# Will this change to a Trainium2 kernel pass its check?

The kernel runs 3 model parts in a row (bertl, mixerl, mpt1b) on the 8 cores of one Trainium2 chip. It is written with Tile and Bass and kept as a source tree under src/, which a build step joins into one file. The check builds it, runs it in the instruction-level simulator with the race detector on, and compares the outputs with a reference. The source before the change passes.

## The change

~~~diff
--- a/src/schedule.py
+++ b/src/schedule.py
@@ -113,8 +113,8 @@
         channels.norm(k)
 def third_link(k):
     a = k.a
-    outs = [a[n][:] for n in ("alln0", "alln1", *(f"mrp{j}" for j in range(6)), *(f"rp{j}" for j in range(6, 10)))]
-    with Link(k, "channels", 12, outs) as link:
+    outs = ("alln0", "alln1", *(f"mrp{j}" for j in range(6)), *(f"rp{j}" for j in range(6, 10)), "palln")
+    with Link(k, "channels", 13, [a[n][:] for n in outs]) as link:
         channels.flip(k)
         for c in range(2):
             link.gather(a[f"alln{c}"][:], a["n1T"][:, c], "R p k t -> S p R k t", hold=True)
@@ -139,13 +139,13 @@
                 rows.add_up(k, "B", [6, 7, 8, 9])
         channels.begin(k, 0, [0, 1, 2])
         channels.finish(k, 0, [3], lambda made: mpt1b_rows.norm(k, made))
+        mpt1b_rows.flip(k)
+        link.gather(a["palln"][:], a["pnT"][:], "R p k t -> S p R k t", hold=True)
 def fourth_link(k):
     a = k.a
     every = [k.every[0][768:1280, :], k.every[1][:, :], k.every[2][:, :]]
-    with Link(k, "mpt", 19, [a[n][:] for n in ("palln", *(f"prp{i}" for i in range(8)))] + every) as link:
-        mpt1b_rows.flip(k)
-        link.gather(a["palln"][:], a["pnT"][:], "R p k t -> S p R k t", hold=True)
-        rows.second_norm(k, "B")
+    rows.second_norm(k, "B")
+    with Link(k, "mpt", 18, [a[f"prp{i}"][:] for i in range(8)] + every) as link:
         warm(k, 16, 0)
         for m in range(8):
             k.stream.drip()
~~~

## Review

The diff moves the palln gather and mpt1b_rows.flip from the "mpt" Link into the end of the "channels" Link and takes rows.second_norm out of the "mpt" Link. Starting from the hunks at lines 113 to 151 of src/schedule.py: what surrounds third_link and fourth_link, and what runs between the two Link blocks?

~~~text
$ cat -n src/schedule.py | sed -n '100,178p'
100	        link.scatter(a["ht"][:], a["h"][:], "R (j q) (S c) -> S (R q) j c", S=8, q=16)
101	        for m in range(2, 4):
102	            up(k, "wu", "allxB", "hidB", m, "bertl")
103	        warm(k, 4, 0)
104	        for j in (6, 7):
105	            down(k, "wd", "hidB", j - 6, f"part{j}")
106	        warm(k, 14, 0)
107	        tokens.up(k)
108	        tokens.down(k)
109	        link.scatter(a["ot"][:], a["o2"][:], "R (S q) j c -> S (j q) (R c)", S=8, q=16)
110	        for j in (8, 9):
111	            down(k, "wd", "hidB", j - 6, f"part{j}")
112	        warm(k, 12, 0)
113	        channels.norm(k)
114	def third_link(k):
115	    a = k.a
116	    outs = [a[n][:] for n in ("alln0", "alln1", *(f"mrp{j}" for j in range(6)), *(f"rp{j}" for j in range(6, 10)))]
117	    with Link(k, "channels", 12, outs) as link:
118	        channels.flip(k)
119	        for c in range(2):
120	            link.gather(a[f"alln{c}"][:], a["n1T"][:, c], "R p k t -> S p R k t", hold=True)
121	        channels.keep(k)
122	        warm(k, 26, 0)
123	        for j in range(6, 10):
124	            send_part(k, link, f"rp{j}", f"part{j}")
125	        mpt1b_loads.down(k)
126	        folds = iter(range(16))
127	        for m in range(4):
128	            up(k, "cwu", "alln0", "mhid0", m, "mixerl")
129	            mpt1b_rows.fold(k, next(folds))
130	        for j in range(6):
131	            down(k, "cwd", f"mhid{j // 3}", j % 3, f"mpart{j}")
132	            send_part(k, link, f"mrp{j}", f"mpart{j}")
133	            for _ in range(3 if j < 4 else 0):
134	                mpt1b_rows.fold(k, next(folds))
135	            copy_out(k, 0, j)
136	            for m in {0: (0, 1), 1: (2,), 2: (3,)}.get(j, ()):
137	                up(k, "cwu", "alln1", "mhid1", m, "mixerl")
138	            if j == 2:
139	                rows.add_up(k, "B", [6, 7, 8, 9])
140	        channels.begin(k, 0, [0, 1, 2])
141	        channels.finish(k, 0, [3], lambda made: mpt1b_rows.norm(k, made))
142	def fourth_link(k):
143	    a = k.a
144	    every = [k.every[0][768:1280, :], k.every[1][:, :], k.every[2][:, :]]
145	    with Link(k, "mpt", 19, [a[n][:] for n in ("palln", *(f"prp{i}" for i in range(8)))] + every) as link:
146	        mpt1b_rows.flip(k)
147	        link.gather(a["palln"][:], a["pnT"][:], "R p k t -> S p R k t", hold=True)
148	        rows.second_norm(k, "B")
149	        warm(k, 16, 0)
150	        for m in range(8):
151	            k.stream.drip()
152	            mlp.up(k, a[f"pwu{m // 4}"], a["palln"], a["phid"], m, None, 0, wm=m % 4)
153	            if m == 1:
154	                channels.finish(k, 1, [4, 5])
155	                rows_out(k, link, 0, 6, 10, a["y0B"][:])
156	                rows_out(k, link, 1, 0, 6, a["y1"][:])
157	        copies = iter([*((0, j) for j in range(6, 10)), *((1, j) for j in range(6))])
158	        for i, (g, n) in enumerate(PIECES):
159	            for _ in range(2 if i < 5 else 0):
160	                copy_out(k, *next(copies))
161	            mlp.down(k, a[f"pwd{n}"], a["phid"], g, a[f"ppart{i}"])
162	            link.scatter(a[f"prp{i}"][:], a[f"ppart{i}"][:], "R (S x) n -> S (R x) n", S=8)
163	            if i >= LAG:
164	                finish_piece(k, link, i - LAG)
165	        for i in range(len(PIECES) - LAG, len(PIECES)):
166	            finish_piece(k, link, i)
167	def y2_rows(k, g, cols):
168	    return (t[128 * g : 128 * g + 128, cols].rearrange("(j r q) c -> j r q c", r=8, q=8) for t in (k.every[2], k.outs[2]))
169	def finish_piece(k, link, i):
170	    g, n = PIECES[i]
171	    mpt1b_rows.finish(k, i)
172	    dst, out = y2_rows(k, g, slice(512 * n, 512 * n + 512))
173	    mine = k.a[f"y2_{i}"]
174	    home.send(k, link, lambda r: dst[:, r], mine[:], own=[(out[j, 0], mine[8 * j : 8 * j + 8, :]) for j in range(2)])
175	    if n >= 2:
176	        src, out = y2_rows(k, g, slice(0, 1536) if n == 2 else slice(1536, 2048))
177	        with k.tc.If(k.pid == 0):
178	            for j in range(2):
~~~

Those lines showed that fourth_link ran flip, gather and second_norm inside its own Link, with nothing between the blocks. The Link count and held gathers are the first question. Following Link, mpt1b_rows and the tiles of the diff: where are Link, palln, pnT, prp and second_norm defined or used?

~~~text
$ grep -rnE 'class Link|Link\(|palln|pnT|second_norm|hold=|def flip|"prp|prp\{|n1T|def fold|def norm|_link\b' src
src/mpt1b/rows.py:6:def norm(k, made):
src/mpt1b/rows.py:14:def flip(k):
src/mpt1b/rows.py:24:            dst = a["pnT"][:, 4 * half : 4 * half + 4, :]
src/mpt1b/rows.py:28:            s.ends(e, a["pnT"], a.pairs[2])
src/mpt1b/rows.py:30:def fold(k, i):
src/mpt1b/rows.py:47:        full = s.pe.mark(nc.tensor.matmul(bank, lhsT=a["s16"][:], rhs=a[f"prp{i}"][:], start=False, stop=True))
src/mpt1b/rows.py:51:        s.ends(full, a["ident"], a["y1"], a["s16"], a[f"prp{i}"])
src/mpt1b/plan.py:3:    "palln": (127488, (128, 8, 8, 32), BF, 4, 5),
src/mpt1b/plan.py:8:    "pnT": (119296, (128, 8, 32), BF, 5, 5),
src/mpt1b/plan.py:15:    PLAN[f"prp{_i}"] = (100864 + 1024 * _i, (128, 512), BF, 5, 5)
src/bertl/inproj.py:3:def flip_tile(k, j, dve=True):
src/bertl/rows.py:63:def norm_b(k):
src/bertl/rows.py:67:def flip_b(k):
src/bertl/rows.py:103:def second_norm(k, g):
src/bertl/rows.py:110:    with Section(k, "second_norm" + g) as s:
src/schedule.py:35:        first_link(k)
src/schedule.py:36:        second_link(k)
src/schedule.py:37:        third_link(k)
src/schedule.py:38:        fourth_link(k)
src/schedule.py:58:def first_link(k):
src/schedule.py:60:    with Link(k, "attention", 4, [a[n][:] for n in ("recvA", "recvB", "allxA0", "allxA1")]) as link:
src/schedule.py:72:            link.gather(a[f"allxA{c}"][:], a["x1TA"][:, c], "R p k t -> S p R k t", hold=c == 0)
src/schedule.py:73:def second_link(k):
src/schedule.py:76:    with Link(k, "tokens", 10, [*outs, k.every[0][0:768, :]]) as link:
src/schedule.py:97:        rows.second_norm(k, "A")
src/schedule.py:114:def third_link(k):
src/schedule.py:117:    with Link(k, "channels", 12, outs) as link:
src/schedule.py:120:            link.gather(a[f"alln{c}"][:], a["n1T"][:, c], "R p k t -> S p R k t", hold=True)
src/schedule.py:142:def fourth_link(k):
src/schedule.py:145:    with Link(k, "mpt", 19, [a[n][:] for n in ("palln", *(f"prp{i}" for i in range(8)))] + every) as link:
src/schedule.py:147:        link.gather(a["palln"][:], a["pnT"][:], "R p k t -> S p R k t", hold=True)
src/schedule.py:148:        rows.second_norm(k, "B")
src/schedule.py:152:            mlp.up(k, a[f"pwu{m // 4}"], a["palln"], a["phid"], m, None, 0, wm=m % 4)
src/schedule.py:162:            link.scatter(a[f"prp{i}"][:], a[f"ppart{i}"][:], "R (S x) n -> S (R x) n", S=8)
src/common/flip.py:2:def flip_rows(k, src, rows, pair, out, cols, gain, bias, *after):
src/common/exchange.py:2:class Link:
src/common/exchange.py:20:    def scatter(self, out, in_, pattern, hold=False, **sizes):
src/common/exchange.py:22:    def gather(self, out, in_, pattern, hold=False, **sizes):
src/mixerl/tokens.py:5:def norm(k):
src/mixerl/plan.py:17:    "n1T": (206848, (128, 2, 8, 48), BF, 3, 4),
(44 lines in all)
~~~

The grep put Link at src/common/exchange.py line 2, flip at src/mpt1b/rows.py line 14, and gave palln bytes from 127488 and pnT from 119296 with last fields 4, 5 and 5, 5. From Link in the diff: what does its count decide, and what does hold do?

~~~text
$ cat -n src/common/exchange.py | sed -n '1,60p'
1	from src.common import layout
2	class Link:
3	    def __init__(self, k, name, sends, outs):
4	        self.k, self.name, self.n = k, name, 0
5	        self.guard = k.tc.collective(replica_groups=layout.GROUPS, shared_outs=outs, sems=sends)
6	    def __enter__(self):
7	        self.cc = self.guard.__enter__()
8	        self.k.link = self
9	        return self
10	    def __exit__(self, *exc):
11	        assert exc[0] or self.n == len(self.cc.sems), (self.name, self.n)
12	        return self.guard.__exit__(*exc)
13	    def take(self):
14	        self.n += 1
15	        return self.cc.sems[self.n - 1]
16	    def _send(self, out, in_, hold, **word):
17	        sem = self.take()
18	        inc = self.cc.remote_dma_broadcast_einops(out, in_, remote_sem=sem, **word)
19	        self.cc.wait_inc(sem, inc, acquire=[out], block_collective=hold)
20	    def scatter(self, out, in_, pattern, hold=False, **sizes):
21	        self._send(out, in_, hold, rearrange=pattern, sizes=sizes or None)
22	    def gather(self, out, in_, pattern, hold=False, **sizes):
23	        self._send(out, in_, hold, repeat=pattern, sizes=sizes or None)
~~~

From the same grep, flip at src/mpt1b/rows.py line 14 writes pnT, whose plan fields are 5, 5, and the diff moves it into the third Link. Which engines, PSUM banks and pairs does flip use?

~~~text
$ cat -n src/mpt1b/rows.py | sed -n '1,60p'
1	from src.common import norms
2	from src.common.ctx import ACT, ALU
3	from src.common.section import Section
4	from src.mixerl.config import COL
5	from src.mpt1b.config import EPS, PIECES
6	def norm(k, made):
7	    a, s = k.a, k.s
8	    x, ln = a["y1"], a["ln6"]
9	    marks = [norms.half_stats(k, ln, n, x[:64, n * 512 : (n + 1) * 512], made[n]) for n in range(2)]
10	    mean, r, m = norms.rstd(k, ln, 64, EPS, *marks)
11	    m = norms.center(k, s.dve, a["pn"][:64], x[:64], mean, r, m)
12	    s.ends(m, ln, a["pn"])
13	    return m
14	def flip(k):
15	    nc, a = k.nc, k.a
16	    with Section(k, "mpt_flip") as s:
17	        for half in range(2):
18	            bank = a.pairs[2][:, half, :256]
19	            for n in range(4):
20	                f = (4 * half + n) * 128
21	                mm = nc.tensor.matmul(bank[:, n * 64 : (n + 1) * 64], lhsT=a["pn"][:64, f : f + 128], rhs=a["ident"][:64, :64], start=True, stop=True)
22	            full = s.pe.mark(mm)
23	            src = bank.rearrange("p (f t two) -> p f t two", f=4, two=2)[:, :, :, 1]
24	            dst = a["pnT"][:, 4 * half : 4 * half + 4, :]
25	            line = s.dve if half else s.act
26	            line.wait(full)
27	            e = line.mark(nc.vector.tensor_copy(out=dst, in_=src) if half else nc.scalar.copy(out=dst, in_=src))
28	            s.ends(e, a["pnT"], a.pairs[2])
29	        s.ends(full, a["pn"], a["ident"])
30	def fold(k, i):
31	    nc, a = k.nc, k.a
32	    h, f = i // 8, i % 8
33	    w, tmp = a[f"pwu{h}"], a[f"fold{i % 2}"]
34	    g0, g1 = (a["cols1"][:, COL["g_m"] + j : COL["g_m"] + j + 1] for j in (f, f + 8))
35	    with Section(k, f"fold{i}") as s:
36	        m = s.act.mark(nc.scalar.activation(out=tmp[:], in_=w[:, f + 8, :], func=ACT.Copy, scale=g1))
37	        s.dve.wait(m)
38	        m = s.dve.mark(nc.vector.scalar_tensor_tensor(out=w[:, f, :], in0=w[:, f, :], scalar=g0, in1=tmp[:], op0=ALU.mult, op1=ALU.add))
39	        s.ends(m, w, tmp, a["cols1"])
40	def finish(k, i):
41	    nc, a = k.nc, k.a
42	    g, n = PIECES[i]
43	    with Section(k, f"finish_p{i}") as s:
44	        bank = a.bank(4 + i % 4)[:16]
45	        odd = a["ident"][:64, 32 * g : 32 * g + 32].rearrange("p (x two) -> p x two", two=2)[:, :, 1]
46	        nc.tensor.matmul(bank, lhsT=odd, rhs=a["y1"][:64, n % 2 * 512 : n % 2 * 512 + 512], start=True, stop=False)
47	        full = s.pe.mark(nc.tensor.matmul(bank, lhsT=a["s16"][:], rhs=a[f"prp{i}"][:], start=False, stop=True))
48	        line = s.dve if i % 2 else s.act
49	        line.wait(full)
50	        e = line.mark((nc.vector.tensor_copy if i % 2 else nc.scalar.copy)(out=a[f"y2_{i}"][:], in_=bank))
51	        s.ends(full, a["ident"], a["y1"], a["s16"], a[f"prp{i}"])
52	        s.ends(e, a[f"y2_{i}"], a.pairs[2 + i % 4 // 2])
~~~

The same grep put second_norm at src/bertl/rows.py line 103; the diff moves it ahead of the fourth Link and behind the flip and gather. Which tiles, engines and waits does it use?

~~~text
$ cat -n src/bertl/rows.py | sed -n '60,125p'
60	        m = _project(k, "B")[1]
61	        k.s.ends(m, k.a.pairs[S["B"][3]])
62	        _flip(k, "A", normed)
63	def norm_b(k):
64	    with Section(k, "norm_b"):
65	        m = _norm(k, "B", [None, None])[1]
66	        k.s.ends(m, k.a["nrmB"], k.a.pairs[S["B"][3]])
67	def flip_b(k):
68	    with Section(k, "flip_b"):
69	        _flip(k, "B", [])
70	def keep(k, g):
71	    a = k.a
72	    rows = GROUPS[g][1]
73	    sn, tn, i, _ = S[g]
74	    mean, r = a[f"ln{i}"][:rows, 12:13], a[f"ln{i}"][:rows, 16:17]
75	    x, t = a[sn][:rows], a[tn][:rows]
76	    with Section(k, "keep" + g) as s:
77	        m = norms.affine(k, s.dve, x, t, x, mean, r, a["r_ga"][:rows], a["r_bab"][:rows])
78	        if g == "A":
79	            s.act.wait(m)
80	            hi = s.act.mark(k.nc.scalar.copy(out=a["hi"][:], in_=x))
81	            s.dve.wait(hi)
82	            m = s.dve.mark(k.nc.vector.tensor_tensor(out=a["lo"][:], in0=x, in1=a["hi"][:], op=ALU.subtract))
83	            s.ends(m, a["hi"], a["lo"])
84	        s.ends(m, a[sn], a[tn], a[f"ln{i}"], a["r_ga"], a["r_bab"])
85	def add_up(k, g, js, residual=False):
86	    nc, a = k.nc, k.a
87	    tiles, rows = GROUPS[g]
88	    pair = SUMS
89	    first = [] if g == "B" else [(a["ident"][:rows, :rows], "hi"), (a["ident"][:rows, :rows], "lo")]
90	    parts = (first if residual else []) + [(a["sel" + g][:, j - tiles[0], :], f"rp{j}") for j in js]
91	    with Section(k, "add_up" + g) as s:
92	        for n in range(2):
93	            c, bank = slice(n * 512, (n + 1) * 512), a.pairs[pair][:rows, n, :]
94	            for lhsT, src in parts:
95	                start = src == ("hi" if g == "A" else f"rp{tiles[0]}")
96	                mm = nc.tensor.matmul(bank, lhsT=lhsT, rhs=a[src][:, c], start=start, stop=src == f"rp{tiles[-1]}")
97	        m = s.pe.mark(mm)
98	        s.ends(m, a.pairs[pair], *(a[src] for _, src in parts))
99	        if js:
100	            s.ends(m, a["sel" + g])
101	        if residual:
102	            s.ends(m, a["ident"])
103	def second_norm(k, g):
104	    nc, a = k.nc, k.a
105	    rows = GROUPS[g][1]
106	    sn, tn, i, _ = S[g]
107	    pair = SUMS
108	    ln = a[f"ln{2 + i}"]
109	    y0 = a["y0" + g]
110	    with Section(k, "second_norm" + g) as s:
111	        marks = []
112	        for n in range(2):
113	            src = a.pairs[pair][:rows, n, :]
114	            if g == "B":
115	                x = a[sn][:rows, n * 512 : (n + 1) * 512]
116	                s.dve.wait(s.dve.mark(nc.vector.tensor_tensor(out=x, in0=src, in1=x, op=ALU.add)))
117	                src = x
118	            marks.append(norms.half_stats(k, ln, n, src))
119	        mean, r, m = norms.rstd(k, ln, rows, EPS, *marks)
120	        src = a.pairs[pair][:rows].rearrange("p n c -> p (n c)") if g == "A" else a[sn][:rows]
121	        m = norms.affine(k, s.dve, y0[:], a[tn][:rows], src, mean, r, a["r_gm"][:rows], a["r_bm"][:rows], m)
122	        s.ends(m, a.pairs[pair], ln, a[tn], y0, a["r_gm"], a["r_bm"], *([a[sn]] if g == "B" else []))
~~~

The Link passes its count to sems and asserts it at exit; the third block lists 2 gathers, 4 rp and 6 mrp sends, plus 1, so 13. Open hazards: palln's earlier bytes at remote arrival, pnT's neighbours at 119296, bank order on pair 2 against SUMS, and the held gather. Which tiles lie around both ranges, and what is SUMS?

~~~text
$ grep -rnE 'SUMS =|\(1[0-3][0-9]{4}( \+ [^,]*)?, \(|^PLAN|PLAN\[|PLAN\b.*import|import.*PLAN|stage|phase' src
src/mpt1b/plan.py:2:PLAN = {
src/mpt1b/plan.py:3:    "palln": (127488, (128, 8, 8, 32), BF, 4, 5),
src/mpt1b/plan.py:4:    "fold0": (137728, (128, 512), F32, 4, 4),
src/mpt1b/plan.py:5:    "fold1": (139776, (128, 512), F32, 4, 4),
src/mpt1b/plan.py:7:    "pn": (117248, (96, 1024), BF, 5, 5),
src/mpt1b/plan.py:8:    "pnT": (119296, (128, 8, 32), BF, 5, 5),
src/mpt1b/plan.py:11:    PLAN[f"pwd{_i}"] = (_at, (128, 8, 512), BF, 4, 5)
src/mpt1b/plan.py:13:    PLAN[f"pwu{_i}"] = (150016 + 16384 * _i, (128, 16, 512), BF, 2, 5)
src/mpt1b/plan.py:15:    PLAN[f"prp{_i}"] = (100864 + 1024 * _i, (128, 512), BF, 5, 5)
src/mpt1b/plan.py:16:    PLAN[f"ppart{_i}"] = (109056 + 1024 * _i, (128, 512), BF, 5, 5)
src/mpt1b/plan.py:17:    PLAN[f"y2_{_i}"] = (67584 + 1024 * _i, (16, 512), BF, 5, 5)
src/bertl/rows.py:7:SUMS = 3
src/bertl/plan.py:2:PLAN = {
src/bertl/plan.py:16:    "allxB": (100864, (128, 8, 8, 64), BF, 1, 3),
src/bertl/plan.py:17:    "xT0": (129536, (128, 8, 640), BF, 0, 0),
src/bertl/plan.py:18:    "xT1": (139776, (128, 8, 640), BF, 0, 0),
src/bertl/plan.py:19:    "s": (133632, (128, 1024), F32, 1, 2),
src/bertl/plan.py:20:    "t": (137728, (128, 1024), F32, 1, 3),
src/bertl/plan.py:48:    PLAN["r_" + _n] = (67584 + 2048 * _i, (96, 1024), BF, 0, 4 if _n in ("gm", "bm") else 2)
src/bertl/plan.py:50:    PLAN[f"p{_i}"] = (109056 + 2048 * _i, (128, 2, 512), BF, 1, 1)
src/bertl/plan.py:51:PLAN["ls"] = (117248, (128, 512), F32, 1, 1)
src/bertl/plan.py:52:PLAN["rec"] = (119296, (128, 512), F32, 1, 1)
src/bertl/plan.py:54:    PLAN[f"x{_j}"] = (109056 + 2048 * _j, (128, 1024), BF, 0, 0)
src/bertl/plan.py:56:    PLAN[f"part{_j}"] = (109056 + 2048 * _j, (128, 1024), BF, 2, 3)
src/bertl/plan.py:57:    PLAN[f"rp{_j}"] = (121344 + 2048 * _j, (128, 1024), BF, 1, 3)
src/bertl/plan.py:59:    PLAN[f"part{6 + _j}"] = (43008 + 2048 * _j, (128, 1024), BF, 3, 4)
src/bertl/plan.py:60:    PLAN[f"rp{6 + _j}"] = (100864 + 2048 * _j, (128, 1024), BF, 4, 4)
src/common/arena.py:25:            assert last < first2 or last2 < first, f"{name} [{lo}, {hi}) and {name2} [{lo2}, {hi2}) share bytes in one phase"
src/common/plan.py:2:PLAN = {
src/common/plan.py:14:    PLAN[f"ln{_i}"] = (3616 + 96 * _i, (128, 24), F32, 0, 5)
src/mixerl/plan.py:2:PLAN = {
src/mixerl/plan.py:20:    "mhid0": (109056, (128, 4, 3, 128), BF, 4, 4),
src/mixerl/plan.py:21:    "mhid1": (112128, (128, 4, 3, 128), BF, 4, 4),
src/mixerl/plan.py:25:    PLAN[f"mpart{_j}"] = (115200 + 2048 * _j, (128, 1024), BF, 4, 4)
src/mixerl/plan.py:26:    PLAN[f"mrp{_j}"] = (_at, (128, 1024), BF, 3, 4)
~~~

The Link hands its outs to k.tc.collective and passes hold as block_collective with acquire on the out tile. From those names in src/common/exchange.py lines 5, 18 and 19: where does lib define them?

~~~text
$ grep -rnE 'block_collective|shared_outs|def collective|class .*Collective|def wait_inc|def remote_dma_broadcast_einops' lib/concourse
(library or docs, not printed)
~~~

The grep showed SUMS is 3, rp3 and rp4 (last phase 3) under palln, and mpart2 (phase 4) starting at pnT's 119296; in lib it pointed to lib/concourse/tile.py lines 603 to 746. From src/common/arena.py line 25 in that result: how are phases and slots realised?

~~~text
$ cat -n src/common/arena.py | sed -n '1,75p'
1	from src.common.ctx import BF, F32
2	BASE = 16512
3	SIZE = 212800
4	BYTES = {BF: 2, F32: 4}
5	def plan_of(layers):
6	    plan = {}
7	    for rows in layers:
8	        for name, row in rows.items():
9	            assert name not in plan, name
10	            plan[name] = row
11	    return plan
12	def check(plan):
13	    spans = []
14	    for name, (off, shape, dt, first, last) in plan.items():
15	        size = BYTES[dt]
16	        for n in shape[1:]:
17	            size *= n
18	        assert off % 32 == 0 and off + size <= SIZE, (name, off, size)
19	        spans.append((off, off + size, first, last, name))
20	    spans.sort()
21	    for i, (lo, hi, first, last, name) in enumerate(spans):
22	        for lo2, hi2, first2, last2, name2 in spans[i + 1 :]:
23	            if lo2 >= hi:
24	                break
25	            assert last < first2 or last2 < first, f"{name} [{lo}, {hi}) and {name2} [{lo2}, {hi2}) share bytes in one phase"
26	class Arena:
27	    def __init__(self, nc, plan):
28	        check(plan)
29	        self.nc, self.plan, self.placed = nc, plan, {}
30	        self.pairs = [nc.alloc_psum_tensor(f"pair{i}", [128, 2, 512], F32) for i in range(4)]
31	    def __getitem__(self, name):
32	        if name not in self.placed:
33	            off, shape, dt, _, _ = self.plan[name]
34	            self.placed[name] = self.nc.alloc_sbuf_tensor_at(name, list(shape), dt, offset=BASE + off)
35	        return self.placed[name]
36	    def bank(self, i):
37	        return self.pairs[i // 2][:, i % 2, :]
~~~

The grep pointed to lib/concourse/tile.py line 603 for the collective's context and lines 727 to 746 for wait_inc. The palln hazard turns on these: what orders the gather and the fourth Link on Pool?

~~~text
$ cat -n lib/concourse/tile.py | sed -n '603,682p'
(library or docs, not printed)
~~~

The arena places tensors at fixed addresses and checks phases without slots; the lib page said that a collective's ready signal and transfers, and those of later collectives on the same barrier semaphores, stay in program order on the Pool queue. It did not show how shared_outs are guarded locally. Ordering of rp3, rp4 and mpart2 against palln and pnT depends on Section, imported at src/mpt1b/rows.py line 3: what do ends and mark give Tile?

~~~text
$ cat -n src/common/section.py | sed -n '1,75p'
1	class Line:
2	    def __init__(self, section, eng, sem):
3	        self.section, self.eng, self.sem, self.n, self.seen = section, eng, sem, 0, {}
4	    def mark(self, inst):
5	        inst.then_inc(self.sem, 1)
6	        self.n += 1
7	        return self, self.n
8	    def wait(self, *marks):
9	        for m in marks:
10	            if isinstance(m, list):
11	                self.wait(*m)
12	            elif m is not None and m[0].section is self.section and self.seen.get(m[0], 0) < m[1]:
13	                self.eng.wait_ge(m[0].sem, m[1])
14	                self.seen[m[0]] = m[1]
15	    def last(self):
16	        return (self, self.n) if self.n else None
17	class Sems:
18	    def __init__(self, tc):
19	        names = ("pe", "act", "dve", "pool")
20	        self.sets = [{n: tc.alloc_semaphore(f"{n}_{i}") for n in names} for i in range(3)]
21	        self.turn = 0
22	    def take(self):
23	        self.turn += 1
24	        return self.sets[self.turn % len(self.sets)]
25	class Section:
26	    def __init__(self, k, name):
27	        self.k, self.name = k, name
28	    def __enter__(self):
29	        nc, sems = self.k.nc, self.k.sems.take()
30	        self.pe = Line(self, nc.tensor, sems["pe"])
31	        self.act = Line(self, nc.scalar, sems["act"])
32	        self.dve = Line(self, nc.vector, sems["dve"])
33	        self.pool = Line(self, nc.gpsimd, sems["pool"])
34	        self.done = {}
35	        self.k.s = self
36	        self.guard = self.k.tc.tile_critical(name=self.name, done=self.done)
37	        self.guard.__enter__()
38	        return self
39	    def ends(self, mark, *tensors):
40	        if mark[0].section is self:
41	            self.done.setdefault((mark[0].sem, mark[1]), []).extend(t[:] for t in tensors)
42	    def __exit__(self, *exc):
43	        if exc[0] is None:
44	            for line in (self.pe, self.act, self.dve, self.pool):
45	                if line.n:
46	                    self.done.setdefault((line.sem, line.n), [])
47	        return self.guard.__exit__(*exc)
~~~

Section passes done marks per tensor to tile_critical and rotates three semaphore sets by Section order, which the diff keeps (flip, then second_norm). Open are the guard on palln's bytes at the third ready signal and slot reuse by 18 later sends. At lib/concourse/tile.py lines 692 to 746, from the earlier grep: what do shared_outs, acquire and block_collective wait for?

~~~text
$ cat -n lib/concourse/tile.py | sed -n '683,762p'
(library or docs, not printed)
~~~

The lib lines showed that a wait_inc with block_collective=True executes as a Pool wait, but not the local guard of shared_outs. Starting from rp3, rp4 and Link's count: where are rp tiles read (add_up), what are the _at offsets of mrp and pwd, who uses k.link, and how large is the slot ring?

~~~text
$ grep -rnE 'add_up\(|\brp\{|"rp3"|"rp4"|xT[01{]|\.link\b|link\.take|\b_at\b|TileContext\(|collective_sem|def rows_out|def send_part|home\.send|link\.scatter|warm\(k, [0-9]+, 0\):|def warm' src
src/mpt1b/plan.py:10:for _i, _at in enumerate((187904, 196096, 51200, 59392)):
src/mpt1b/plan.py:11:    PLAN[f"pwd{_i}"] = (_at, (128, 8, 512), BF, 4, 5)
src/bertl/inproj.py:5:    x, out = a[f"x{j}"], a[f"xT{j // 5}"]
src/bertl/inproj.py:36:            mm = nc.tensor.matmul(bank, lhsT=a[w][:, n, :], rhs=a[f"xT{b}"][:, n, c0 : c0 + 320], start=n == 0, stop=n == 7)
src/bertl/inproj.py:60:                lhsT = a[f"xT{b}"][:, f, (t0 + t) * 128 : (t0 + t + 1) * 128]
src/bertl/rows.py:85:def add_up(k, g, js, residual=False):
src/bertl/rows.py:90:    parts = (first if residual else []) + [(a["sel" + g][:, j - tiles[0], :], f"rp{j}") for j in js]
src/bertl/rows.py:95:                start = src == ("hi" if g == "A" else f"rp{tiles[0]}")
src/bertl/rows.py:96:                mm = nc.tensor.matmul(bank, lhsT=lhsT, rhs=a[src][:, c], start=start, stop=src == f"rp{tiles[-1]}")
src/bertl/plan.py:17:    "xT0": (129536, (128, 8, 640), BF, 0, 0),
src/bertl/plan.py:18:    "xT1": (139776, (128, 8, 640), BF, 0, 0),
src/bertl/plan.py:57:    PLAN[f"rp{_j}"] = (121344 + 2048 * _j, (128, 1024), BF, 1, 3)
src/bertl/plan.py:60:    PLAN[f"rp{6 + _j}"] = (100864 + 2048 * _j, (128, 1024), BF, 4, 4)
src/bertl/attention.py:50:        names += ["xT0", "xT1", "ident", "wq", "wk", "wv", "vecs0", "cols0", "q0", "q1", "k0", "k1", "v", "bv", "nm", "part", "ls", "rec"]
src/schedule.py:46:def send_part(k, link, dst, src):
src/schedule.py:47:    link.scatter(k.a[dst][:], k.a[src][:], "R (S q) n -> S (R q) n", S=8)
src/schedule.py:48:def rows_out(k, link, i, first, last, src):
src/schedule.py:50:    home.send(k, link, lambda r: dst[:, r], src)
src/schedule.py:64:        link.scatter(a["recvA"][:], a["mixA"][:], "R p S t -> S p R t")
src/schedule.py:66:        link.scatter(a["recvB"][:], a["mixB"][:], "R p S t -> S p R t")
src/schedule.py:75:    outs = [a[n][:] for n in ("allxB", *(f"rp{j}" for j in range(6)), "ht", "ot")]
src/schedule.py:88:            send_part(k, link, f"rp{j}", f"part{j}")
src/schedule.py:94:        rows.add_up(k, "A", [0, 1, 2, 3, 4], residual=True)
src/schedule.py:96:        rows.add_up(k, "A", [5])
src/schedule.py:100:        link.scatter(a["ht"][:], a["h"][:], "R (j q) (S c) -> S (R q) j c", S=8, q=16)
src/schedule.py:109:        link.scatter(a["ot"][:], a["o2"][:], "R (S q) j c -> S (j q) (R c)", S=8, q=16)
src/schedule.py:116:    outs = [a[n][:] for n in ("alln0", "alln1", *(f"mrp{j}" for j in range(6)), *(f"rp{j}" for j in range(6, 10)))]
src/schedule.py:124:            send_part(k, link, f"rp{j}", f"part{j}")
src/schedule.py:139:                rows.add_up(k, "B", [6, 7, 8, 9])
src/schedule.py:162:            link.scatter(a[f"prp{i}"][:], a[f"ppart{i}"][:], "R (S x) n -> S (R x) n", S=8)
src/schedule.py:174:    home.send(k, link, lambda r: dst[:, r], mine[:], own=[(out[j, 0], mine[8 * j : 8 * j + 8, :]) for j in range(2)])
src/common/warm.py:2:def warm(k, n, pair):
src/common/home.py:6:    sem, total = link.take(), 0
src/common/exchange.py:8:        self.k.link = self
src/mixerl/plan.py:24:for _j, _at in enumerate((67584, 69632, 71680, 77824, 133632, 135680)):
src/mixerl/plan.py:26:    PLAN[f"mrp{_j}"] = (_at, (128, 1024), BF, 3, 4)
src/mixerl/channels.py:33:def add_up(k, part, tiles):
src/mixerl/channels.py:46:        s.ends(add_up(k, part, tiles)[1], k.a.pairs[PARTS[part][2]])
src/mixerl/channels.py:51:        made, marks = add_up(k, part, tiles), []
~~~

The grep answered for rp3 and rp4: their reader is rows.add_up, run for A at src/schedule.py line 94, before third_link; mrp4 and mrp5 sit at 133632 and 135680. It did not show the slot ring's size or k.link users beyond exchange.py line 8. The local guard of shared_outs remains unread. Does the changed kernel pass with these two points open?

## Verdict

1. The change sends palln in the third Link instead of the fourth. Flip, gather and second_norm keep their order; the fourth ready signal moves behind them.
2. Counts: exchange.py line 11 asserts them. Third: 2 gathers + 4 rp + 6 mrp + 1 = 13. Fourth loses one of 19, so 18. This point is closed.
3. palln bytes: 127488 + 8*8*32*2 = 131584. The third ready signal now frees them instead of the fourth. arena.py line 25 refuses phase 4 sharers, since palln is already 4 to 5. Printed earlier tenants include rp3 (127488), rp4 (129536) and xT0 (129536, phase 0). rp3 and rp4 are read at schedule.py line 94, before third_link; rows.py line 98 reports the end to Tile. This risk weighs most. That the ready signal waits for local readers of shared_outs was not read, so this remains open, likely safe.
4. pnT (119296) overlies mpart2 (115200 + 2*2048). Flip followed mpart2's send before and still does; Tile's wait for that send was not read, likely unchanged.
5. PSUM: flip uses pair 2, second_norm SUMS = 3, in unchanged order. Section turns also stay unchanged.
6. Pool: palln's held wait now precedes the fourth ready signal. Cores reach the gather through the third Link's sends, so no cycle was seen. The ring's size is open.
7. No hazard read fires.

Forecast: passes.

## The check

~~~text
tile_stack_bertl_mixerl_mpt1b.py: 33 modules, 1257 lines
Relative error of output 0 in the simulator: 3.111e-03
Relative error of output 1 in the simulator: 4.729e-03
Relative error of output 2 in the simulator: 5.478e-03
1 passed
~~~

## What the pass rests on

The check passed with three outputs compared. The grep lines put mpart5 at 115200 + 2048*5 = 125440, ending at 127488 where palln begins. That disjoint placement is the candidate guard, since palln may now land during the third Link. Following palln to src/mpt1b/plan.py line 3: which tiles of phase 5 would an offset of 125440 meet?

~~~text
$ cat -n src/mpt1b/plan.py | sed -n '1,20p'
1	from src.common.ctx import BF, F32
2	PLAN = {
3	    "palln": (127488, (128, 8, 8, 32), BF, 4, 5),
4	    "fold0": (137728, (128, 512), F32, 4, 4),
5	    "fold1": (139776, (128, 512), F32, 4, 4),
6	    "phid": (96768, (128, 8, 2, 128), BF, 5, 5),
7	    "pn": (117248, (96, 1024), BF, 5, 5),
8	    "pnT": (119296, (128, 8, 32), BF, 5, 5),
9	}
10	for _i, _at in enumerate((187904, 196096, 51200, 59392)):
11	    PLAN[f"pwd{_i}"] = (_at, (128, 8, 512), BF, 4, 5)
12	for _i in range(2):
13	    PLAN[f"pwu{_i}"] = (150016 + 16384 * _i, (128, 16, 512), BF, 2, 5)
14	for _i in range(8):
15	    PLAN[f"prp{_i}"] = (100864 + 1024 * _i, (128, 512), BF, 5, 5)
16	    PLAN[f"ppart{_i}"] = (109056 + 1024 * _i, (128, 512), BF, 5, 5)
17	    PLAN[f"y2_{_i}"] = (67584 + 1024 * _i, (16, 512), BF, 5, 5)
~~~

The earlier grep listed src/mixerl/channels.py line 33 for add_up and line 51 in the function that the third Link calls as finish. The question is whether a peer's palln can arrive before this core's mpart5 is sent. From those names: which mrp tiles do begin and finish of part 0 read before mpt1b_rows.norm?

~~~text
$ cat -n src/mixerl/channels.py | sed -n '1,75p'
1	from src.common import norms
2	from src.common.ctx import ALU
3	from src.common.flip import flip_rows
4	from src.common.section import Section
5	from src.mixerl.config import COL, EPS
6	PARTS = ((range(0, 4), slice(0, 64), 2), (range(4, 6), slice(64, 96), 2))
7	def norm(k):
8	    nc, a = k.nc, k.a
9	    ln = a["ln5"]
10	    with Section(k, "channel_norm") as s:
11	        marks = []
12	        for n in range(2):
13	            c = slice(n * 512, (n + 1) * 512)
14	            m = s.dve.mark(nc.vector.tensor_tensor(out=a["x1m"][:, c], in0=a["ot"][:, c], in1=a["y0A"][:, c], op=ALU.add))
15	            marks.append(norms.half_stats(k, ln, n, a["x1m"][:, c], m))
16	        mean, r, m = norms.rstd(k, ln, 96, EPS, *marks)
17	        for n in range(2):
18	            c = slice(n * 512, (n + 1) * 512)
19	            m = norms.center(k, s.dve, a["n1"][:, c], a["x1m"][:, c], mean, r, m)
20	        s.ends(m, a["x1m"], a["ot"], a["y0A"], ln, a["n1"])
21	def flip(k):
22	    a = k.a
23	    with Section(k, "flip_c") as s:
24	        marks = flip_rows(k, a["n1"][:], 96, 3, lambda f: a["n1T"][:, :, f, :], a["cols1"], COL["g_c0"], COL["b_c0"])
25	        for m in marks:
26	            s.ends(m, a["n1T"], a.pairs[3], a["cols1"])
27	        s.ends(s.pe.last(), a["n1"], a["ident"])
28	def keep(k):
29	    a = k.a
30	    with Section(k, "keep_m") as s:
31	        m = s.dve.mark(k.nc.vector.tensor_tensor(out=a["x1m"][:], in0=a["x1m"][:], in1=a["r_bcd"][:], op=ALU.add))
32	        s.ends(m, a["x1m"], a["r_bcd"])
33	def add_up(k, part, tiles):
34	    nc, a, s = k.nc, k.a, k.s
35	    every, rows, pair = PARTS[part]
36	    marks = []
37	    for n in range(2):
38	        for j in tiles:
39	            bank, rhs = a.pairs[pair][rows, n, :], a[f"mrp{j}"][:, n * 512 : (n + 1) * 512]
40	            mm = nc.tensor.matmul(bank, lhsT=a["selA"][:, j, rows], rhs=rhs, start=j == every[0], stop=j == every[-1])
41	        marks.append(s.pe.mark(mm))
42	    s.ends(marks[1], a["selA"], *(a[f"mrp{j}"] for j in tiles))
43	    return marks
44	def begin(k, part, tiles):
45	    with Section(k, f"begin_m{part}") as s:
46	        s.ends(add_up(k, part, tiles)[1], k.a.pairs[PARTS[part][2]])
47	def finish(k, part, tiles, then=None):
48	    nc, a = k.nc, k.a
49	    _, rows, pair = PARTS[part]
50	    with Section(k, f"finish_m{part}") as s:
51	        made, marks = add_up(k, part, tiles), []
52	        for n in range(2):
53	            c = slice(n * 512, (n + 1) * 512)
54	            s.dve.wait(made[n])
55	            m = s.dve.mark(nc.vector.tensor_tensor(out=a["y1"][rows, c], in0=a.pairs[pair][rows, n, :], in1=a["x1m"][rows, c], op=ALU.add))
56	            marks.append(m)
57	        s.ends(m, a["x1m"], a.pairs[pair])
58	        s.ends(then(marks) if then else m, a["y1"])
~~~

The earlier grep listed src/mixerl/plan.py lines 20, 21, 25 and 26 with mhid, mpart and mrp. The candidate patch would put palln over mpart5 at 125440. From that list: which other tiles of phases 4 and 5 does this plan hold, and do any lie between 125440 and 129536?

~~~text
$ cat -n src/mixerl/plan.py | sed -n '1,30p'
1	from src.common.ctx import BF, F32
2	PLAN = {
3	    "wtu": (6144, (128, 6, 512), BF, 0, 4),
4	    "wtd": (12288, (128, 4, 768), BF, 0, 4),
5	    "cwu": (18432, (128, 8, 512), BF, 0, 4),
6	    "cwd": (26624, (128, 4, 1024), BF, 0, 4),
7	    "r_gt": (79872, (96, 1024), BF, 0, 4),
8	    "r_bt": (81920, (96, 1024), BF, 0, 4),
9	    "r_bcd": (83968, (96, 1024), BF, 0, 4),
10	    "ht": (4544, (128, 6, 128), BF, 1, 3),
11	    "ot": (194048, (96, 1024), BF, 1, 3),
12	    "x1m": (183808, (96, 1024), F32, 3, 4),
13	    "h": (187904, (96, 1024), BF, 3, 3),
14	    "h1": (189952, (128, 4, 128), BF, 3, 3),
15	    "o2": (190976, (128, 6, 128), BF, 3, 3),
16	    "n1": (196096, (96, 1024), BF, 3, 3),
17	    "n1T": (206848, (128, 2, 8, 48), BF, 3, 4),
18	    "alln0": (88576, (128, 8, 8, 48), BF, 3, 4),
19	    "alln1": (94720, (128, 8, 8, 48), BF, 3, 4),
20	    "mhid0": (109056, (128, 4, 3, 128), BF, 4, 4),
21	    "mhid1": (112128, (128, 4, 3, 128), BF, 4, 4),
22	    "y1": (204800, (96, 1024), BF, 4, 5),
23	}
24	for _j, _at in enumerate((67584, 69632, 71680, 77824, 133632, 135680)):
25	    PLAN[f"mpart{_j}"] = (115200 + 2048 * _j, (128, 1024), BF, 4, 4)
26	    PLAN[f"mrp{_j}"] = (_at, (128, 1024), BF, 3, 4)
~~~

begin and finish of part 0 read mrp0 to mrp3 between them, so a peer's palln waits for no mpart5 send from this core. Besides palln itself, phase 5 has no printed tile between 125440 and 129536. Following shared_outs from lib/concourse/tile.py line 692: does the build itself refuse local writes to a declared output after the ready signal?

~~~text
$ grep -rnE shared_outs lib/concourse/tile.py
(library or docs, not printed)
~~~

Lines 980 and 1124 assert that a send's target is declared, so dropping the declaration would only be refused. The grep did not show any check of local writes. It pointed to lib/concourse/tile.py lines 2329 to 2445 for the entry: does the ready signal refuse a later local writer of shared_outs?

~~~text
$ cat -n lib/concourse/tile.py | sed -n '2336,2415p'
(library or docs, not printed)
~~~

The read lines showed no refusal of a later local writer. The patch puts palln over mpart5, which the third Link writes after its ready signal. Does the check catch a peer's palln transfer that nothing orders behind mpart5's write and send?

With palln in the third Link, peers may write its bytes once that Link's barrier is passed. The safety rests on palln (127488 to 131584) sharing no bytes with tiles used after it. At 125440, where mpart5 starts, a peer's gather follows that peer's reads of mrp0 to mrp3 and waits for no mpart5 send here. The transfer should then be unordered with the local writes of mpart5 and with its send's reads. Phases 5 to 5 keep arena.py's assertion silent.

~~~diff
--- a/src/mpt1b/plan.py
+++ b/src/mpt1b/plan.py
@@ -1,6 +1,6 @@
 from src.common.ctx import BF, F32
 PLAN = {
-    "palln": (127488, (128, 8, 8, 32), BF, 4, 5),
+    "palln": (125440, (128, 8, 8, 32), BF, 5, 5),
     "fold0": (137728, (128, 512), F32, 4, 4),
     "fold1": (139776, (128, 512), F32, 4, 4),
     "phid": (96768, (128, 8, 2, 128), BF, 5, 5),
~~~

The kernel likely builds, and the race detector should report a data race (RaceCondition) between a remote write of palln and a core's write of mpart5 or the read of mpart5 by its send.

~~~text
tile_stack_bertl_mixerl_mpt1b.py: 33 modules, 1257 lines
E   concourse.bass_interp.WorkerRaceCondition: Worker process crashed during simulation: 2 (exit code 1), 3 (exit code 1), 4 (exit code 1), 5 (exit code 1), 6 (exit code 1), 8 (exit code 1)
E   Worker 2 raised bass_rust.RaceCondition: Multi-core race on timed_kernel/palln_2167: prior op issued by core 1, current op issued by core 3 (detected on core 1)
E   WRITE(timed_kernel/palln_2167) without proper synchronization with prior op READ(timed_kernel/mpart5_2676) that updates DMAHOSTGEN0_88 to 128, but this WRITE only waited on DMAHOSTGEN0_88 >= 96. The prior op reads the source of core 1's remote-DMA group 28: 5 of 8 directions arrived; core 1 semaphore 134: arrival value 34, this WRITE is ordered after 32; core 4 semaphore 134: arrival value 36, this WRITE is ordered after 32; core 3 semaphore 134: arrival value 38, this WRITE is ordered after 32; core 5 semaphore 134: arrival value 38, this WRITE is ordered after 32; core 7 semaphore 134: arrival value 38, this WRITE is ordered after 32 (semaphore values counted in increments since the start of the program).
E   Prior Instruction I-2694 :  PL RemoteDMABroadcastHostgenTriggerAnt wait:S[DMAHOSTGEN0_88]>=112 out=[dt.bfloat16@timed_kernel/mrp5_2162_set:[[1024, 128], [1, 1024]]] in=[dt.bfloat16@timed_kernel/mpart5_2676_set:[[1024, 128], [1, 1024]]] contiguous_bytes=2048 remote_sem=134 remote_sem_name=collective_2_88 local_sem_update=SyncUpdate(sync_type='semaphore', id=150, ant_name='DMAHOSTGEN0_88', update_mode='sem-add-imm', update_value=16, update_reg=None) src_stride_d=4194304 src_stride_i=262144 src_stride_j=0 dst_stride_s=4194304 dst_stride_i=262144 dst_stride_j=0 dim_i=16 dim_j=1 dst_shared=False cce=0 cce_dtype=0 replica_group_size=8 port_peer_only=False  layer=timed_kernel
E   Current Instruction I-2760 :  PL RemoteDMABroadcastHostgenTriggerAnt wait:S[DMAHOSTGEN0_88]>=128 out=[dt.bfloat16@timed_kernel/palln_2167_set:[[2048, 128], [1, 2048]]] in=[dt.bfloat16@timed_kernel/pnT_2748_set:[[256, 128], [1, 256]]] contiguous_bytes=512 remote_sem=135 remote_sem_name=collective_3_88 local_sem_update=SyncUpdate(sync_type='semaphore', id=151, ant_name='DMAHOSTGEN1_88', update_mode='sem-add-imm', update_value=16, update_reg=None) src_stride_d=0 src_stride_i=262144 src_stride_j=0 dst_stride_s=512 dst_stride_i=262144 dst_stride_j=0 dim_i=128 dim_j=1 dst_shared=False cce=0 cce_dtype=0 replica_group_size=8 port_peer_only=False  layer=timed_kernel
E   Prior READ AP: PhysicalAccessPattern(ap=[[1024, 16], [1, 1024]], offset=65536, dtype=dt.bfloat16, dynamic_ap_info=None, memref='timed_kernel/mpart5_2676', memsetref='timed_kernel/mpart5_2676_set', shape_register=None, bass_ap=None)
E   Current WRITE AP: PhysicalAccessPattern(ap=[[2048, 128], [1, 256]], offset=768, dtype=dt.bfloat16, dynamic_ap_info=None, memref='timed_kernel/palln_2167', memsetref='timed_kernel/palln_2167_set', shape_register=None, bass_ap=None)
E   Shadow view of prior READ:945
E   Shadow view of current WRITE:1566
E   Prior Instruction Traceback:
E     File "test_sim_stack_bertl_mixerl_mpt1b.py", line 1161, in test_tile_stack_bertl_mixerl_mpt1b
E       _rtest()
E     File "test_sim_stack_bertl_mixerl_mpt1b.py", line 867, in test_tile_stack_bertl_mixerl_mpt1b
E       _ret = tile_stack_bertl_mixerl_mpt1b_kernel(tc, ins, outs)
E     File "src/main.py:6, in tile_stack_bertl_mixerl_mpt1b_kernel
E       schedule__run(tc, ins, outs)
E     File "src/schedule.py:37, in schedule__run
E       schedule__third_link(k)
E     File "src/schedule.py:132, in schedule__third_link
E       schedule__send_part(k, link, f"mrp{j}", f"mpart{j}")
E     File "src/schedule.py:47, in schedule__send_part
E       link.scatter(k.a[dst][:], k.a[src][:], "R (S q) n -> S (R q) n", S=8)
E     File "src/common/exchange.py:21, in scatter
E       self._send(out, in_, hold, rearrange=pattern, sizes=sizes or None)
E     File "src/common/exchange.py:18, in _send
E       inc = self.cc.remote_dma_broadcast_einops(out, in_, remote_sem=sem, **word)
E     File "concourse/tile.py", line 989, in remote_dma_broadcast_einops
E     File "concourse/bass.py", line 830, in remote_dma_broadcast_einops
E   Current Instruction Traceback:
E     File "test_sim_stack_bertl_mixerl_mpt1b.py", line 1161, in test_tile_stack_bertl_mixerl_mpt1b
E       _rtest()
E     File "test_sim_stack_bertl_mixerl_mpt1b.py", line 867, in test_tile_stack_bertl_mixerl_mpt1b
E       _ret = tile_stack_bertl_mixerl_mpt1b_kernel(tc, ins, outs)
E     File "src/main.py:6, in tile_stack_bertl_mixerl_mpt1b_kernel
E       schedule__run(tc, ins, outs)
E     File "src/schedule.py:37, in schedule__run
E       schedule__third_link(k)
E     File "src/schedule.py:143, in schedule__third_link
...
E       trigger = self.tc.nc.gpsimd.remote_dma_broadcast_einops(
E     File "concourse/bass.py", line 830, in remote_dma_broadcast_einops
E   (The other workers' errors are in this exception's `raised`, and on stderr.)
1 failed
~~~

## Why

In src/mpt1b/plan.py palln covers 127488 to 131584, and by src/mixerl/plan.py mpart5 ends at 127488, so a peer's gather into palln in the third Link meets no bytes of mpart5. The try with palln at 125440 bears this out: RaceCondition named core 3's write of palln and core 1's send reading mpart5, a read that raises DMAHOSTGEN0_88 to 128, while the write had waited only for 96. The runs do not isolate the order behind earlier tenants of palln's bytes, such as rp3 and rp4, or the slot ring. In these runs the kernel passed with palln starting where mpart5 ends, gathered in the fourth Link or in the third, and failed with palln gathered in the third over mpart5, where a peer's write was not ordered behind the send reading mpart5.

Read before the verdict: src/schedule.py:100-178, src/common/exchange.py:1-60, src/mpt1b/rows.py:1-60, src/bertl/rows.py:60-125, src/common/arena.py:1-75, lib/concourse/tile.py:603-682, src/common/section.py:1-75, lib/concourse/tile.py:683-762.
